# Will this change to a Trainium2 kernel pass its check?

The kernel runs 3 model parts in a row (stable3, qwenmoe, mobilellm) on the 8 cores of one Trainium2 chip. It is written with Tile and Bass and kept as a source tree under src/, which a build step joins into one file. The check builds it, runs it in the instruction-level simulator with the race detector on, and compares the outputs with a reference. The source before the change passes.

## The change

~~~diff
--- a/src/common/arena.py
+++ b/src/common/arena.py
@@ -3,12 +3,12 @@
 from src.common.kit import BF16, F32
 FIXED = {
     "tab32": ([128, WIDTH], F32), "tab16": ([128, WIDTH], BF16), "place": ([128, 4, 96], BF16), "minus_half": ([128, 12], F32),
-    "gain2": ([128, 512], BF16), "gates": ([128, 4, 96], F32), "ga": ([128, 2], F32), "gm": ([128, 2], F32), "turn": ([128, 128], BF16),
+    "gain2": ([128, 512], BF16), "gates": ([128, 4, 96], F32), "ga": ([72, 2], F32), "gm": ([128, 2], F32), "turn": ([128, 128], BF16),
     "stat": ([128, 64], F32),
     "x_all": ([96, 2560], BF16), "hid1": ([128, 7, 96], BF16), "y0": ([128, 512], BF16), "hid2": ([128, 12, 96], BF16),
     "ss2_row": ([1, 12], F32), "ss2_all": ([8, 12], F32), "var2": ([8, 12], F32), "r2_own": ([8, 12], F32), "part_o": ([96, 512], BF16),
-    "got2": ([96, 2048], BF16), "got_o": ([96, 512], BF16), "y1b": ([64, 448], BF16), "y0r": ([32, 512], BF16),
-    "xt": ([128, 2, 48], BF16), "xg": ([128, 2, 48], BF16), "sq3": ([128, 2, 48], F32),
+    "got2": ([96, 896], BF16), "gots": ([96, 4, 144], BF16), "y1r": ([48, 2, 144], BF16), "got_o": ([96, 512], BF16), "y1b": ([64, 448], BF16), "y0r": ([32, 512], BF16),
+    "xt": ([128, 2, 48], BF16), "xg": ([72, 2, 48], BF16), "x32": ([72, 2, 48], F32), "sq3": ([72, 2, 48], F32),
     "p": ([128, 193], F32), "pb": ([128, 193], BF16), "pt": ([96, 2, 128], BF16), "dg": ([128, 120], BF16), "pn": ([6, 120], BF16),
     "mt": ([128, 9, 6], BF16), "x2": ([128, 2, 48], F32), "sq4": ([128, 2, 48], F32), "pay": ([128, 2, 48], BF16),
     "ss_row": ([1, 48], F32), "rdiag": ([48, 48], F32), "r4": ([128, 48], F32), "gate4": ([128, 144], F32), "up4": ([128, 144], F32),
@@ -35,7 +35,7 @@
         "got1": (0, [96, 2048], BF16),
         "part_a0": (0, [112, 576], BF16), "part_a1": (1152, [112, 576], BF16), "part_b": (2304, [96, 896], BF16),
     },
-    "tokens": {"ht2": (0, [128, 8, 192], BF16), "y1a": (0, [96, 384], BF16), "part4": (768, [112, 576], BF16)},
+    "tokens": {"ht2": (0, [128, 8, 192], BF16), "part4": (768, [112, 576], BF16)},
 }
 RING = 118 * 1024
 def size_of(shape, dtype):
--- a/src/common/exchange.py
+++ b/src/common/exchange.py
@@ -1,12 +1,12 @@
 import concourse.bass as bass
 from concourse.engine_type import EngineType
 from concourse.replica_groups import get_cc_xor_peer_info
-from src.common.halves import HALF, HIGH, landing, owners_piece
+from src.common.halves import landing, owners_piece
 from src.common.kit import CORES, F32
 from src.mobilellm.config import LOWER, UPPER
 LANDINGS = {
-    "y0 parts": ("got1",), "h2": ("ht2", "ss2_all"), "y1 parts": ("gotf",), "qkv parts": ("gq",), "row parts": ("got2",), "mix": ("mt_all",),
-    "h4": ("h4a", "h4b"), "h4 sums": ("ss_all",), "rows": ("out0", "out1"), "rest parts": ("got2", "got_o"), "mlp parts": ("got4",),
+    "y0 parts": ("got1",), "h2": ("ht2", "ss2_all"), "y1 parts": ("gotf",), "qkv parts": ("gq",), "second parts": ("gots",), "mix": ("mt_all",),
+    "h4": ("h4a", "h4b"), "h4 sums": ("ss_all",), "y0 rows": ("out0",), "y1 rows": ("out1",), "rest parts": ("got2", "got_o"), "mlp parts": ("got4",),
     "rest rows": ("out0b", "out1b"), "y2 rows": ("out2",),
 }
 class Exchange:
--- a/src/common/outputs.py
+++ b/src/common/outputs.py
@@ -8,4 +8,13 @@
         mm = fold(kit, ps, kit.c16["fold12"][:96, :], [mem[got][:, first + width * n:first + width * n + width] for n in range(blocks)], width)
         shown = deal(kit, [(pe, pe.inc(mm), mem[name][:], ps[:32 * blocks, 0:width])])
         ends(sec, shown, mem[name], mem[got], mem["tab16"], ps)
+def mine(kit, name, gots, bank):
+    mem, pe = kit.mem, kit.lines["pe"]
+    with section(kit, f"rows_{name}") as sec:
+        for n, got in enumerate(gots):
+            for r in range(4):
+                mm = kit.nc.tensor.matmul(mem.bank[bank][:48, 144 * n:144 * n + 144], lhsT=kit.c16["twice48"][:96, :], rhs=mem[got][:, r, :],
+                                          start=n == r == 0, stop=r == 3, skip_group_check=True)
+        shown = deal(kit, [(pe, pe.inc(mm), mem[name][:].rearrange("p n f -> p (n f)"), mem.bank[bank][:48, 0:144 * len(gots)])])
+        ends(sec, shown, mem[name], *(mem[got] for got in gots), mem["tab16"], mem.bank[bank])
 
--- a/src/common/vectors.py
+++ b/src/common/vectors.py
@@ -2,6 +2,7 @@
 from src.common.kit import ALU, ds
 from src.common.lines import section
 SPREAD, TURN, GATES = 0, 1, 2
+GAINS = ((0, 72), (72, 72), (144, 128), (272, 16))
 def load(kit):
     nc, ins, mem, small = kit.nc, kit.ins, kit.mem, kit.lines["small"]
     rows = mem["rows"]
@@ -19,8 +20,7 @@
     nc, mem, pool = kit.nc, kit.mem, kit.lines["pool"]
     for ap in (kit.c32["ones"], kit.c16["ones"]):
         pool.inc(nc.gpsimd.memset(ap, 1.0))
-    for name in ("ga", "gm"):
-        pool.inc(nc.gpsimd.memset(mem[name][:], 0.0))
+    pool.inc(nc.gpsimd.memset(mem["gm"][:], 0.0))
     pool.wait(nc.gpsimd, pool.inc(nc.gpsimd.memset(mem["place32"][:], 0.0)))
     core = nc.gpsimd.partition_id()
     for n in range(4):
@@ -34,10 +34,8 @@
         lines["small"].wait(nc.tensor, lines["small"].total)
         first = pe.inc(nc.tensor.matmul(bank[SPREAD][:], lhsT=c16["spread4"][:4, :], rhs=rows[0:4, 0:512], start=True, stop=True))
         one = c16["ident"][0:1, 0:1]
-        for v in range(2):
-            for i, (at, n) in enumerate(((0, 128), (128, 16))):
-                at += 512 + 144 * v
-                nc.tensor.matmul(bank[TURN][:n, 64 + 2 * v + i:65 + 2 * v + i], lhsT=rows[0:1, at:at + n], rhs=one, start=True, stop=True)
+        for c, (at, n) in enumerate(GAINS):
+            nc.tensor.matmul(bank[TURN][:n, 64 + c:65 + c], lhsT=rows[0:1, 512 + at:512 + at + n], rhs=one, start=True, stop=True)
         second = pe.inc(nc.tensor.matmul(bank[TURN][:, 0:64], lhsT=c16["ones"][0:1, :], rhs=rows[0:1, 800:864], start=True, stop=True))
         for e in range(3):
             mm = nc.tensor.matmul(bank[GATES][:, 96 * e:96 * e + 96], lhsT=mem["gates_in"][:, e:e + 1].broadcast_to([96, 128]),
@@ -52,9 +50,8 @@
             made = nc.vector.tensor_tensor(out=parts[:, k].rearrange("p (n f) -> p n f", n=4), in0=c32[name].rearrange("p (n f) -> p n f", n=4),
                                            in1=angle, op=ALU.mult)
         made = dve.inc(made)
-        for v, name in enumerate(("ga", "gm")):
-            for i, n in enumerate((128, 16)):
-                nc.vector.tensor_copy(out=mem[name][:n, i:i + 1], in_=bank[TURN][:n, 64 + 2 * v + i:65 + 2 * v + i])
+        for c, (at, n) in enumerate(GAINS):
+            nc.vector.tensor_copy(out=mem[("ga", "gm")[c // 2]][:n, c % 2:c % 2 + 1], in_=bank[TURN][:n, 64 + c:65 + c])
         dve.wait(nc.vector, made)
         dve.inc(nc.vector.tensor_tensor(out=mem["turn"][:], in0=parts[:, 0], in1=parts[:, 1], op=ALU.add))
         pe.wait(nc.scalar, third)
--- a/src/mobilellm/config.py
+++ b/src/mobilellm/config.py
@@ -11,6 +11,7 @@
     return 32 * (i // BAND) + 6 * (i % BAND)
 HID = 3
 ROWS_MINE = [(0, 128), (128, 16)]
+EVEN = 72
 PROJECT = (0, 1, 2)
 UPPER = 64
 SUMS = 960
@@ -20,18 +21,16 @@
 SPARE = 2
 KEY_FLIP = (0, 1)
 QK, V, SS, FLIP, ROT, SCORES, MIX, PN = (0, 3), 1, 2, 4, 7, 0, 2, 1
-def both(ap):
-    return ap[:, 0:128].rearrange("p (i t) -> p i t", i=2)[:, :, 0:48]
+def both(ap, rows=128):
+    return ap[:rows, 0:128].rearrange("p (i t) -> p i t", i=2)[:, :, 0:48]
 def loads_project(ins):
     def pieces(t):
-        out = []
-        for i, (first, rows) in enumerate(ROWS_MINE):
-            at = 0
-            for name, width in (("q", D), ("k", 384), ("v", 384)):
-                out.append((t[:rows, i, at:at + width], ins[f"mobilellm_w_{name}"][first:first + rows, :]))
-                at += width
+        out, at = [], 0
+        for name, width in (("q", D), ("k", 384), ("v", 384)):
+            out.append((t[:, :, at:at + width], ins[f"mobilellm_w_{name}"].rearrange("(i p) n -> p i n", i=2)))
+            at += width
         return out
-    return [Load("mo_qkv", [128, 2, 1920], pieces)]
+    return [Load("mo_qkv", [EVEN, 2, 1920], pieces)]
 def loads_past(ins, name):
     src = ins[f"mobilellm_{name}_past"].rearrange("b g (p h) e -> p (b g) (h e)", h=2)
     return [Load(f"mo_{name}", [96, 36, 128], lambda t: [(t[:], src)])]
@@ -45,5 +44,5 @@
         main, rest = w[:, 0:128].rearrange("r p n -> p r n"), w[:, 128:MINE]
         out.append(Load(f"mo_{name}", [128, TILES, 384], lambda t, main=main, rest=rest: [(t[:, 0:8, :], main), (t[:, 8, :], rest)]))
     wd = ins["mobilellm_w_down"].rearrange("(k p) n -> p k n", p=128)
-    return out + [Load("mo_down", [128, HID, D], lambda t: [(t[..., a:a + 384], wd[..., a:a + 384]) for a in (0, 384, 768)])]
+    return out + [Load("mo_down", [128, HID, D], lambda t: [(t[:], wd)])]
 
--- a/src/mobilellm/project.py
+++ b/src/mobilellm/project.py
@@ -3,20 +3,23 @@
 from src.common.lines import section
 from src.common.products import along
 from src.common.warm import warm
-from src.mobilellm.config import D, PROJECT, ROWS_MINE, SPARE, SQ, SUMS, UPPER, XT, both
+from src.mobilellm.config import D, EVEN, PROJECT, ROWS_MINE, SPARE, SQ, SUMS, UPPER, XT, both
+def added(kit, at, tiles):
+    mem, mm = kit.mem, None
+    for i, (first, rows) in enumerate(tiles):
+        for r in range(4):
+            mm = kit.nc.tensor.matmul(mem.bank[XT][:rows, at + 64 * i:at + 64 * i + 48], lhsT=mem["gotf"][:, r, first:first + rows],
+                                      rhs=kit.c16["twice48"][:96, :], start=r == 0, stop=r == 3)
+    return mm
 def features(kit):
     nc, mem, pe, dve = kit.nc, kit.mem, kit.lines["pe"], kit.lines["dve"]
-    xt, xg, sq, sums = mem["xt"], mem["xg"], mem["sq3"], both(mem.bank[XT])
-    for i, (first, rows) in enumerate(ROWS_MINE):
-        for r in range(4):
-            mm = nc.tensor.matmul(mem.bank[XT][:rows, 64 * i:64 * i + 48], lhsT=mem["gotf"][:, r, first:first + rows],
-                                  rhs=kit.c16["twice48"][:96, :], start=r == 0, stop=r == 3)
-    folded = pe.inc(mm)
-    pe.wait(nc.vector, folded)
-    gain = mem["ga"][:].rearrange("p (i o) -> p i o", o=1).broadcast_to([128, 2, 48])
+    xg, sq, x32 = mem["xg"], mem["sq3"], mem["x32"]
+    sums = both(mem.bank[XT], EVEN)
+    pe.wait(nc.vector, pe.inc(added(kit, 0, [(0, EVEN), (EVEN, EVEN)])))
+    gain = mem["ga"][:].rearrange("p (i o) -> p i o", o=1).broadcast_to([EVEN, 2, 48])
     scaled = dve.inc(nc.vector.tensor_tensor(out=xg[:], in0=sums, in1=gain, op=ALU.mult))
-    dve.wait(nc.vector, dve.inc(nc.vector.tensor_copy(out=xt[:], in_=sums)))
-    return folded, scaled, dve.inc(nc.vector.tensor_tensor(out=sq[:], in0=xt[:], in1=xt[:], op=ALU.mult))
+    dve.wait(nc.vector, dve.inc(nc.vector.tensor_copy(out=x32[:], in_=sums)))
+    return scaled, dve.inc(nc.vector.tensor_tensor(out=sq[:], in0=x32[:], in1=x32[:], op=ALU.mult))
 def products(kit, scaled, squared):
     nc, mem, pe, dve, stream = kit.nc, kit.mem, kit.lines["pe"], kit.lines["dve"], kit.stream
     w = stream.wait(nc.tensor, "mo_qkv")
@@ -25,33 +28,35 @@
     for c, b in enumerate(PROJECT):
         if c == 2:
             dve.wait(nc.tensor, squared)
-            for i, (first, rows) in enumerate(ROWS_MINE):
-                mms = along(kit, [mem.bank[SQ][:48, 0:1]], mem["sq3"][:rows, i, :], [kit.c32["ones"][:rows, 0:1]], i == 0, i == 1)
+            for i in range(2):
+                mms = along(kit, [mem.bank[SQ][:48, 0:1]], mem["sq3"][:, i, :], [kit.c32["ones"][:EVEN, 0:1]], i == 0, i == 1)
             summed = pe.inc(mms[-1])
-        for i, (first, rows) in enumerate(ROWS_MINE):
+        for i in range(2):
             width = 384 if c < 2 else 192
             for g in range(2):
                 at = 768 * c + width * g
-                rhs = w[:rows, i, at:at + width]
+                rhs = w[:, i, at:at + width]
                 if at < D:
                     rhs = rhs.rearrange("p (g h e) -> p h g e", g=2, h=3)
-                mm = nc.tensor.matmul(mem.bank[b][UPPER * g:UPPER * g + 48, 0:width], lhsT=mem["xg"][:rows, i, :], rhs=rhs, start=i == 0, stop=i == 1,
+                mm = nc.tensor.matmul(mem.bank[b][UPPER * g:UPPER * g + 48, 0:width], lhsT=mem["xg"][:, i, :], rhs=rhs, start=i == 0, stop=i == 1,
                                       skip_group_check=True, tile_position=(0, UPPER * g))
         done.append((pe, pe.inc(mm)) if c < 2 else (kit.lines["freed"], stream.count_of("mo_qkv")))
     stream.free(mm, "mo_qkv")
     return done, (pe, summed)
 def run(kit, upto):
-    mem, stream = kit.mem, kit.stream
+    mem, stream, pe = kit.mem, kit.stream, kit.lines["pe"]
     pq = mem["pq"]
     with section(kit, "mo_project") as sec:
-        folded, scaled, squared = features(kit)
-        warm(kit, SPARE, 4)
+        scaled, squared = features(kit)
+        warm(kit, SPARE, 2)
         done, sums = products(kit, scaled, squared)
+        x_added = pe.inc(added(kit, 128, ROWS_MINE))
         jobs = [(*at, pq[:, 384 * c:384 * c + width], mem.bank[b][:112, 0:width]) for c, (at, b, width) in enumerate(zip(done, PROJECT, (384, 384, 192)))]
         shown = deal(kit, jobs[:2])
         shown += deal(kit, [(*sums, pq[:48, SUMS:SUMS + 2].bitcast(F32), mem.bank[SQ][:48, 0:1])], "act")
         shown += deal(kit, jobs[2:])
         stream.issue(upto, hold=shown)
-        ends(sec, shown, *(mem[t] for t in ("gotf", "xt", "xg", "sq3", "pq", "ga", "gain2", "tab16", "tab32")),
+        shown += deal(kit, [(pe, x_added, mem["xt"][:], both(mem.bank[XT][:, 128:]))])
+        ends(sec, shown, *(mem[t] for t in ("gotf", "xt", "xg", "x32", "sq3", "pq", "ga", "gain2", "tab16", "tab32")),
              *(mem.bank[b] for b in (*PROJECT, XT)))
 
--- a/src/qwenmoe/config.py
+++ b/src/qwenmoe/config.py
@@ -25,13 +25,11 @@
                 out.append(Load(f"qw_{name}{e}{h}", [128, STEP, J * F], lambda t, src=src: [(t[:], src)]))
     return out
 def loads_down(ins, part):
-    first, end, cuts = {"a": (0, A, ((0, A),)), "b": (A, D, ((0, 512), (512, D - A)))}[part]
+    first, end = {"a": (0, A), "b": (A, D)}[part]
     out = []
     for e in range(EXPERTS):
         w = matrix(ins, "down", e)[:, first:end]
         main, tail = w[0:256].rearrange("(k p) n -> p k n", p=128), w[256:352]
-        def pieces(t, main=main, tail=tail):
-            return [(dst[..., a:b], src[..., a:b]) for a, b in cuts for dst, src in ((t[:, 0:2, :], main), (t[:96, 2, :], tail))]
-        out.append(Load(f"qw_down_{part}{e}", [128, 3, end - first], pieces))
+        out.append(Load(f"qw_down_{part}{e}", [128, 3, end - first], lambda t, main=main, tail=tail: [(t[:, 0:2, :], main), (t[:96, 2, :], tail)]))
     return out
 
--- a/src/schedule.py
+++ b/src/schedule.py
@@ -2,7 +2,6 @@
 from src.common import consts, outputs, vectors
 from src.common.arena import Arena
 from src.common.exchange import Exchange, mine_pieces, row_pieces
-from src.common.halves import HALF, HIGH
 from src.common.kit import Kit
 from src.common.lines import Line, section
 from src.common.stream import Stream
@@ -39,6 +38,7 @@
     vectors.spread(kit)
     head.run(kit)
     x.at("h2").slots_to_all(mem["ht2"], mem["h2t"], mem["ss2_all"], mem["ss2_row"])
+    x.at("y0 rows").to_rank0(row_pieces(mem["out0"], mem["y0"], 4, 512))
     qwenmoe.run(kit, "qw_down_a3", then="qw_down_b0")
     x.at("y1 parts").halves_to_owners(mem["gotf"], mem["part_a0"], hold=True)
 def third_layer(kit, mem, x):
@@ -46,24 +46,23 @@
     kit.fill = Fill(kit)
     project.run(kit, "qw_down_b3")
     x.at("qkv parts").sequences_to_owners(mem["gq"], mem["pq"])
-    blocks = [(mem["got2"][48 * h:48 * h + 48, HALF * g:HALF * g + HALF], mem[f"part_a{h}"][HIGH * g:HIGH * g + 48]) for h in range(2) for g in range(2)]
-    x.at("row parts").rows_to_owners(*blocks)
+    x.at("second parts").halves_to_owners(mem["gots"], mem["part_a1"])
     keys.run(kit)
     attend.run(kit, "mo_gate")
     x.at("mix").slots_to_all(mem["mt_all"], mem["mt"])
     filled(kit, "mix", 12)
-    outputs.rows(kit, "y1a", "got2", 0, 3, 384, 1)
+    outputs.mine(kit, "y1r", ("gotf", "gots"), 1)
     out.run(kit, "mo_down")
     x.at("h4").mine_to_all(mem["h4a"], mem["h4b"], mem["pay"])
     x.at("h4 sums").row_to_all(mem["ss_all"], mem["ss_row"])
-    x.at("rows").to_rank0(row_pieces(mem["out0"], mem["y0"], 4, 512) + row_pieces(mem["out1"], mem["y1a"], 3, 384))
+    x.at("y1 rows").to_rank0([p for h in range(2) for p in mine_pieces(mem["out1"][48 * h:48 * h + 48], mem["y1r"][:, h, :], MINE)])
     filled(kit, "h4", 14, last=True)
-    x.at("rest parts").rows_to_owners((mem["got2"][:, 1152:2048], mem["part_b"][:]), (mem["got_o"][:], mem["part_o"][:]))
+    x.at("rest parts").rows_to_owners((mem["got2"][:], mem["part_b"][:]), (mem["got_o"][:], mem["part_o"][:]))
     mlp.run(kit)
     x.at("mlp parts").halves_to_owners(mem["got4"], mem["part4"])
     nc.sync.dma_start(out=outs[0][:, 0:2048], in_=mem["out0"][:, 0:2048])
     nc.sync.dma_start(out=outs[1][:, 0:1152], in_=mem["out1"][:])
-    outputs.rows(kit, "y1b", "got2", 1152, 2, 448, 6)
+    outputs.rows(kit, "y1b", "got2", 0, 2, 448, 6)
     outputs.rows(kit, "y0r", "got_o", 0, 1, 512, 7)
     x.at("rest rows").to_rank0(row_pieces(mem["out1b"], mem["y1b"], 2, 448) + row_pieces(mem["out0b"], mem["y0r"], 1, 512))
     finish.run(kit)
--- a/src/stable3/layer.py
+++ b/src/stable3/layer.py
@@ -33,7 +33,7 @@
                 sec.ends(line, line.total, mem.bank[b])
         for name in ("rows", "gates_in"):
             sec.ends(lines["small"], lines["small"].total, mem[name])
-        for name in ("tab16", "tab32", "place32", "ga", "gm"):
+        for name in ("tab16", "tab32", "place32", "gm"):
             sec.ends(pool, pool.total, mem[name])
         sec.ends(lines["place"], lines["place"].total, mem["place32"])
 
~~~

## Review

The change moves the xg product of the third layer's projection to even 72-row tiles, adds the tiles gots, y1r and x32, and splits the row exchange in two. In src/mobilellm/project.py, what fills the XT bank, and what stands around the copy of all 128 rows?

~~~text
$ cat -n src/mobilellm/project.py | sed -n '1,60p'
1	from src.common.evacuate import deal, ends
2	from src.common.kit import ALU, F32
3	from src.common.lines import section
4	from src.common.products import along
5	from src.common.warm import warm
6	from src.mobilellm.config import D, PROJECT, ROWS_MINE, SPARE, SQ, SUMS, UPPER, XT, both
7	def features(kit):
8	    nc, mem, pe, dve = kit.nc, kit.mem, kit.lines["pe"], kit.lines["dve"]
9	    xt, xg, sq, sums = mem["xt"], mem["xg"], mem["sq3"], both(mem.bank[XT])
10	    for i, (first, rows) in enumerate(ROWS_MINE):
11	        for r in range(4):
12	            mm = nc.tensor.matmul(mem.bank[XT][:rows, 64 * i:64 * i + 48], lhsT=mem["gotf"][:, r, first:first + rows],
13	                                  rhs=kit.c16["twice48"][:96, :], start=r == 0, stop=r == 3)
14	    folded = pe.inc(mm)
15	    pe.wait(nc.vector, folded)
16	    gain = mem["ga"][:].rearrange("p (i o) -> p i o", o=1).broadcast_to([128, 2, 48])
17	    scaled = dve.inc(nc.vector.tensor_tensor(out=xg[:], in0=sums, in1=gain, op=ALU.mult))
18	    dve.wait(nc.vector, dve.inc(nc.vector.tensor_copy(out=xt[:], in_=sums)))
19	    return folded, scaled, dve.inc(nc.vector.tensor_tensor(out=sq[:], in0=xt[:], in1=xt[:], op=ALU.mult))
20	def products(kit, scaled, squared):
21	    nc, mem, pe, dve, stream = kit.nc, kit.mem, kit.lines["pe"], kit.lines["dve"], kit.stream
22	    w = stream.wait(nc.tensor, "mo_qkv")
23	    dve.wait(nc.tensor, scaled)
24	    done = []
25	    for c, b in enumerate(PROJECT):
26	        if c == 2:
27	            dve.wait(nc.tensor, squared)
28	            for i, (first, rows) in enumerate(ROWS_MINE):
29	                mms = along(kit, [mem.bank[SQ][:48, 0:1]], mem["sq3"][:rows, i, :], [kit.c32["ones"][:rows, 0:1]], i == 0, i == 1)
30	            summed = pe.inc(mms[-1])
31	        for i, (first, rows) in enumerate(ROWS_MINE):
32	            width = 384 if c < 2 else 192
33	            for g in range(2):
34	                at = 768 * c + width * g
35	                rhs = w[:rows, i, at:at + width]
36	                if at < D:
37	                    rhs = rhs.rearrange("p (g h e) -> p h g e", g=2, h=3)
38	                mm = nc.tensor.matmul(mem.bank[b][UPPER * g:UPPER * g + 48, 0:width], lhsT=mem["xg"][:rows, i, :], rhs=rhs, start=i == 0, stop=i == 1,
39	                                      skip_group_check=True, tile_position=(0, UPPER * g))
40	        done.append((pe, pe.inc(mm)) if c < 2 else (kit.lines["freed"], stream.count_of("mo_qkv")))
41	    stream.free(mm, "mo_qkv")
42	    return done, (pe, summed)
43	def run(kit, upto):
44	    mem, stream = kit.mem, kit.stream
45	    pq = mem["pq"]
46	    with section(kit, "mo_project") as sec:
47	        folded, scaled, squared = features(kit)
48	        warm(kit, SPARE, 4)
49	        done, sums = products(kit, scaled, squared)
50	        jobs = [(*at, pq[:, 384 * c:384 * c + width], mem.bank[b][:112, 0:width]) for c, (at, b, width) in enumerate(zip(done, PROJECT, (384, 384, 192)))]
51	        shown = deal(kit, jobs[:2])
52	        shown += deal(kit, [(*sums, pq[:48, SUMS:SUMS + 2].bitcast(F32), mem.bank[SQ][:48, 0:1])], "act")
53	        shown += deal(kit, jobs[2:])
54	        stream.issue(upto, hold=shown)
55	        ends(sec, shown, *(mem[t] for t in ("gotf", "xt", "xg", "sq3", "pq", "ga", "gain2", "tab16", "tab32")),
56	             *(mem.bank[b] for b in (*PROJECT, XT)))
~~~

Which bank numbers do XT, SQ, SPARE and the other names of src/mobilellm/config.py hold, and which of them coincide?

~~~text
$ cat -n src/mobilellm/config.py | sed -n '1,50p'
1	from src.common.stream import Load
2	D, MINE = 1152, 144
3	SEQ, GROUPS, HEADS, E = 6, 6, 3, 64
4	PAIRS = SEQ * GROUPS // 2
5	BAND = 5
6	PITCH = 38
7	KEYS = 193
8	NEW = 96
9	TILES = 9
10	def row_of(i):
11	    return 32 * (i // BAND) + 6 * (i % BAND)
12	HID = 3
13	ROWS_MINE = [(0, 128), (128, 16)]
14	PROJECT = (0, 1, 2)
15	UPPER = 64
16	SUMS = 960
17	LOWER = 962
18	PQ_AT = (0, LOWER, 384, LOWER + 384, 768, LOWER + 768)
19	XT, SQ = 4, 4
20	SPARE = 2
21	KEY_FLIP = (0, 1)
22	QK, V, SS, FLIP, ROT, SCORES, MIX, PN = (0, 3), 1, 2, 4, 7, 0, 2, 1
23	def both(ap):
24	    return ap[:, 0:128].rearrange("p (i t) -> p i t", i=2)[:, :, 0:48]
25	def loads_project(ins):
26	    def pieces(t):
27	        out = []
28	        for i, (first, rows) in enumerate(ROWS_MINE):
29	            at = 0
30	            for name, width in (("q", D), ("k", 384), ("v", 384)):
31	                out.append((t[:rows, i, at:at + width], ins[f"mobilellm_w_{name}"][first:first + rows, :]))
32	                at += width
33	        return out
34	    return [Load("mo_qkv", [128, 2, 1920], pieces)]
35	def loads_past(ins, name):
36	    src = ins[f"mobilellm_{name}_past"].rearrange("b g (p h) e -> p (b g) (h e)", h=2)
37	    return [Load(f"mo_{name}", [96, 36, 128], lambda t: [(t[:], src)])]
38	def loads_out(ins):
39	    src = ins["mobilellm_w_o"].rearrange("(k p) n -> p k n", p=128)
40	    return [Load("mo_o", [128, TILES, MINE], lambda t: [(t[:], src)])]
41	def loads_mlp(ins):
42	    out = []
43	    for name in ("gate", "up"):
44	        w = ins[f"mobilellm_w_{name}"].rearrange("(r f) n -> r f n", f=MINE)
45	        main, rest = w[:, 0:128].rearrange("r p n -> p r n"), w[:, 128:MINE]
46	        out.append(Load(f"mo_{name}", [128, TILES, 384], lambda t, main=main, rest=rest: [(t[:, 0:8, :], main), (t[:, 8, :], rest)]))
47	    wd = ins["mobilellm_w_down"].rearrange("(k p) n -> p k n", p=128)
48	    return out + [Load("mo_down", [128, HID, D], lambda t: [(t[..., a:a + 384], wd[..., a:a + 384]) for a in (0, 384, 768)])]
~~~

XT and SQ are both bank 4, so the change adds matmuls at columns 128 on in bank 4 while the act job reads the sum at column 0. How do docs/ describe the start flag, the accumulate state and two engines in one PSUM bank?

~~~text
$ grep -rnE '[Pp][Ss][Uu][Mm].*(start|bank|accum|zero|clear|pending)|start=|skip_group_check|zero region' docs
(library or docs, not printed)
~~~

The docs lines showed that start clears flags over a whole bank by quadrant, and named the PSUM page for bank collisions. Does lib/concourse check PSUM collisions by bank anywhere in the interpreter or race detector?

~~~text
$ grep -rnE '(psum|PSUM|Psum).{0,60}([Cc]olli|COLLI|same.bank|bank_of|race)|([Cc]olli|race).{0,60}(psum|PSUM)' lib/concourse
(library or docs, not printed)
~~~

The search pointed to lib/concourse/race_detector.pyi line 48 for a rule about two engines in one bank. What exactly does the race detector report for a PE write and another engine's read in the same bank?

~~~text
$ cat -n lib/concourse/race_detector.pyi | sed -n '20,98p'
(library or docs, not printed)
~~~

The detector stub says two engines in one bank and quadrant conflict unless ordered, reads included. With the change, src/mobilellm/project.py has two bank 4 readers dealt after the products, the act copy of the sum and the xt copy. How do deal and ends of src/common/evacuate.py wait, pick engines and increment?

~~~text
$ cat -n src/common/evacuate.py | sed -n '1,60p'
1	def deal(kit, jobs, order="dve act"):
2	    nc = kit.nc
3	    engines = {"dve": (nc.vector, nc.vector.tensor_copy), "act": (nc.scalar, nc.scalar.copy)}
4	    names, out = order.split(), []
5	    for i, (line, count, dst, src) in enumerate(jobs):
6	        name = names[i % len(names)]
7	        eng, copy = engines[name]
8	        line.wait(eng, count)
9	        out.append((kit.lines[name], kit.lines[name].inc(copy(out=dst, in_=src))))
10	    return out
11	def ends(sec, shown, *tensors):
12	    last = {}
13	    for line, count in shown:
14	        last[line] = max(count, last.get(line, 0))
15	    for line, count in last.items():
16	        for t in tensors:
17	            sec.ends(line, count, t)
~~~

deal waits only for its own producer. How do Line.inc, Line.wait, section and ends of src/common/lines.py bind manual instructions to tiles and engines?

~~~text
$ cat -n src/common/lines.py | sed -n '1,70p'
1	from contextlib import contextmanager
2	class Line:
3	    def __init__(self, tc, name):
4	        self.sem = tc.alloc_semaphore(name)
5	        self.name = name
6	        self.total = 0
7	        self.entry = 0
8	    def inc(self, inst, n=1):
9	        inst.then_inc(self.sem, n)
10	        self.total += n
11	        return self.total
12	    def wait(self, engine, count):
13	        engine.wait_ge(self.sem, max(0, count - self.entry))
14	class Section:
15	    def __init__(self):
16	        self.done = {}
17	    def ends(self, line, count, *tensors):
18	        self.done.setdefault((line.sem, count - line.entry), []).extend(t[:] for t in tensors)
19	@contextmanager
20	def section(kit, name):
21	    for line in kit.lines.values():
22	        line.entry = line.total
23	    kit.stream.begin()
24	    sec = Section()
25	    with kit.tc.tile_critical(name=name, done=sec.done):
26	        yield sec
27	        kit.stream.ends(sec)
28	        for line in kit.lines.values():
29	            if line.total > line.entry:
30	                sec.done.setdefault((line.sem, line.total - line.entry), [])
~~~

The sections publish only the tiles given to sec.ends, and lines.py showed that Line.wait adds just the wait named. In src/common/vectors.py, which engine writes ga and gm, on which bank, and who ends ga, once ga has no memset?

~~~text
$ cat -n src/common/vectors.py | sed -n '1,80p'
1	from src.common.consts import MAIN_W, SMALL_W
2	from src.common.kit import ALU, ds
3	from src.common.lines import section
4	SPREAD, TURN, GATES = 0, 1, 2
5	def load(kit):
6	    nc, ins, mem, small = kit.nc, kit.ins, kit.mem, kit.lines["small"]
7	    rows = mem["rows"]
8	    for dst, src in (
9	        (mem["tab32"][:48, MAIN_W:MAIN_W + SMALL_W], kit.tables[1][:, :]),
10	        (rows[0:4, 0:512], ins["qwenmoe_g_m"].rearrange("(n f) -> n f", n=4)),
11	        (rows[0:1, 512:656], ins["mobilellm_g_a"].rearrange("(o f) -> o f", o=1)),
12	        (rows[0:1, 656:800], ins["mobilellm_g_m"].rearrange("(o f) -> o f", o=1)),
13	        (rows[0:1, 800:832], ins["mobilellm_cos"][:, :]),
14	        (rows[0:1, 832:864], ins["mobilellm_sin"][:, :]),
15	        (mem["gates_in"][:], ins["qwenmoe_gates"][:, :]),
16	    ):
17	        small.inc(nc.scalar.dma_start(out=dst, in_=src), 16)
18	def made(kit):
19	    nc, mem, pool = kit.nc, kit.mem, kit.lines["pool"]
20	    for ap in (kit.c32["ones"], kit.c16["ones"]):
21	        pool.inc(nc.gpsimd.memset(ap, 1.0))
22	    for name in ("ga", "gm"):
23	        pool.inc(nc.gpsimd.memset(mem[name][:], 0.0))
24	    pool.wait(nc.gpsimd, pool.inc(nc.gpsimd.memset(mem["place32"][:], 0.0)))
25	    core = nc.gpsimd.partition_id()
26	    for n in range(4):
27	        op = nc.gpsimd.dma_start(out=mem["place32"][32 * n:32 * n + 12, n, :], in_=kit.tables[2][:, ds(42 - core * 6, 96)])
28	        kit.lines["place"].inc(op, 16)
29	def spread(kit):
30	    nc, mem, lines = kit.nc, kit.mem, kit.lines
31	    pe, act, dve, pool = (lines[n] for n in ("pe", "act", "dve", "pool"))
32	    rows, c16, c32, bank = mem["rows"], kit.c16, kit.c32, mem.bank
33	    with section(kit, "vectors") as sec:
34	        lines["small"].wait(nc.tensor, lines["small"].total)
35	        first = pe.inc(nc.tensor.matmul(bank[SPREAD][:], lhsT=c16["spread4"][:4, :], rhs=rows[0:4, 0:512], start=True, stop=True))
36	        one = c16["ident"][0:1, 0:1]
37	        for v in range(2):
38	            for i, (at, n) in enumerate(((0, 128), (128, 16))):
39	                at += 512 + 144 * v
40	                nc.tensor.matmul(bank[TURN][:n, 64 + 2 * v + i:65 + 2 * v + i], lhsT=rows[0:1, at:at + n], rhs=one, start=True, stop=True)
41	        second = pe.inc(nc.tensor.matmul(bank[TURN][:, 0:64], lhsT=c16["ones"][0:1, :], rhs=rows[0:1, 800:864], start=True, stop=True))
42	        for e in range(3):
43	            mm = nc.tensor.matmul(bank[GATES][:, 96 * e:96 * e + 96], lhsT=mem["gates_in"][:, e:e + 1].broadcast_to([96, 128]),
44	                                  rhs=c16["ident"][:96, 0:96], start=True, stop=True)
45	        third = pe.inc(mm)
46	        pe.wait(nc.scalar, first)
47	        act.inc(nc.scalar.copy(out=mem["gain2"][:], in_=bank[SPREAD][:]))
48	        pe.wait(nc.vector, second)
49	        parts = mem["turn_parts"]
50	        for k, name in enumerate(("ident", "lift")):
51	            angle = bank[TURN][:, 32 * k:32 * k + 32].rearrange("p (o f) -> p o f", o=1).broadcast_to([128, 4, 32])
52	            made = nc.vector.tensor_tensor(out=parts[:, k].rearrange("p (n f) -> p n f", n=4), in0=c32[name].rearrange("p (n f) -> p n f", n=4),
53	                                           in1=angle, op=ALU.mult)
54	        made = dve.inc(made)
55	        for v, name in enumerate(("ga", "gm")):
56	            for i, n in enumerate((128, 16)):
57	                nc.vector.tensor_copy(out=mem[name][:n, i:i + 1], in_=bank[TURN][:n, 64 + 2 * v + i:65 + 2 * v + i])
58	        dve.wait(nc.vector, made)
59	        dve.inc(nc.vector.tensor_tensor(out=mem["turn"][:], in0=parts[:, 0], in1=parts[:, 1], op=ALU.add))
60	        pe.wait(nc.scalar, third)
61	        act.inc(nc.scalar.copy(out=mem["gates"][:, 0:3, :].rearrange("p e t -> p (e t)"), in_=bank[GATES][:, 0:288]))
62	        lines["place"].wait(nc.scalar, lines["place"].total)
63	        act.inc(nc.scalar.copy(out=mem["place"][:], in_=mem["place32"][:]))
64	        for line in (act, dve):
65	            for name in ("rows", "gates_in", "gain2", "turn", "turn_parts", "ga", "gm", "gates", "place", "place32", "tab16", "tab32"):
66	                sec.ends(line, line.total, mem[name])
67	            for b in (SPREAD, TURN, GATES):
68	                sec.ends(line, line.total, bank[b])
~~~

vectors.py ends ga on the act and dve lines, so the dropped Pool memset loses no wait of ga. Does the Tile page say that instructions inside a critical section are ordered only by their own waits, also for one PSUM bank?

~~~text
$ grep -rnE 'tile_critical|inside a critical|critical section' docs/trainium-docs/programming-models/02-tile.md
(library or docs, not printed)
~~~

Does src/common/stream.py put any wait on the tensor engine in free, so that x_added comes after the act copy?

~~~text
$ cat -n src/common/stream.py | sed -n '1,75p'
1	from dataclasses import dataclass, field
2	from src.common.arena import RING, size_of
3	from src.common.kit import BF16
4	from src.common.lines import Line
5	SEMS = 16
6	@dataclass
7	class Load:
8	    name: str
9	    shape: list
10	    pieces: object
11	    tensor: object = None
12	    ready: int = 0
13	    line: object = None
14	    after: int = -1
15	    dmas: list = field(default_factory=list)
16	class Stream:
17	    def __init__(self, kit, loads):
18	        self.kit, self.loads, self.issued, self.released = kit, loads, 0, 0
19	        self.by_name = {ld.name: ld for ld in loads}
20	        self.lines = [Line(kit.tc, f"load{i}") for i in range(SEMS)]
21	        for line in self.lines:
22	            kit.lines[line.name] = line
23	        self.freed = kit.lines["freed"] = Line(kit.tc, "freed")
24	        self.plan()
25	    def plan(self):
26	        at, spans, counts = 0, [], [0] * SEMS
27	        for i, ld in enumerate(self.loads):
28	            n = size_of(ld.shape, BF16)
29	            if at + n > RING:
30	                at = 0
31	            ld.tensor = self.kit.mem.put(f"w{i}", ld.shape, BF16, self.kit.mem.ring_at + at)
32	            ld.after = max([i - SEMS] + [k for k, (a, b) in enumerate(spans) if a < at + n and at < b])
33	            spans.append((at, at + n))
34	            at += n
35	            ld.line, ld.dmas = self.lines[i % SEMS], ld.pieces(ld.tensor)
36	            counts[i % SEMS] += 16 * len(ld.dmas)
37	            ld.ready = counts[i % SEMS]
38	        for i in range(1, len(self.loads)):
39	            self.loads[i].after = max(self.loads[i].after, self.loads[i - 1].after)
40	    def issue(self, upto, hold=None):
41	        sync = self.kit.nc.sync
42	        for line, count in hold or ():
43	            line.wait(sync, count)
44	        last = self.loads.index(self.by_name[upto])
45	        while self.issued <= last:
46	            ld = self.loads[self.issued]
47	            if ld.after >= 0:
48	                self.freed.wait(sync, ld.after + 1)
49	            for dst, src in ld.dmas:
50	                count = ld.line.inc(sync.dma_start(out=dst, in_=src), 16)
51	            assert count == ld.ready
52	            self.issued += 1
53	    def wait(self, engine, name):
54	        ld = self.by_name[name]
55	        ld.line.wait(engine, ld.ready)
56	        return ld.tensor
57	    def free(self, inst, name):
58	        assert self.loads[self.released].name == name, (name, self.loads[self.released].name)
59	        self.released += 1
60	        self.freed.inc(inst)
61	    def count_of(self, name):
62	        return self.loads.index(self.by_name[name]) + 1
63	    def begin(self):
64	        self.first = self.released, self.issued
65	    def ends(self, sec):
66	        for i in range(self.first[0], self.released):
67	            sec.ends(self.freed, i + 1, self.loads[i].tensor)
68	        for ld in self.loads[max(self.released, self.first[1]):self.issued]:
69	            sec.ends(ld.line, ld.ready, ld.tensor)
~~~

stream.free puts no wait on the tensor engine. Do along of src/common/products.py and its neighbours put any wait on the tensor engine between the sum and the later fold?

~~~text
$ cat -n src/common/products.py | sed -n '1,40p'
1	def across(kit, spots, weights, tokens, first, last):
2	    mm = None
3	    for spot, w in zip(spots, weights):
4	        mm = kit.nc.tensor.matmul(spot.ap, lhsT=w, rhs=tokens, start=first and spot.opens, stop=last, skip_group_check=True)
5	    return mm
6	class Spot:
7	    def __init__(self, bank, rows, at, width=96):
8	        self.ap, self.opens = bank[:rows, at:at + width], at == 0
9	def along(kit, outs, hidden, rows, start, stop):
10	    return [kit.nc.tensor.matmul(out, lhsT=hidden, rhs=row, start=start, stop=stop, skip_group_check=True) for out, row in zip(outs, rows)]
11	def fold(kit, bank, sel, parts, width, opens=True):
12	    mm = None
13	    for n, part in enumerate(parts):
14	        mm = kit.nc.tensor.matmul(bank[32 * n:32 * n + 32, 0:width], lhsT=sel, rhs=part, start=opens, stop=True, tile_position=(0, 32 * n))
15	    return mm
~~~

along adds no wait. The grep pointed to docs/trainium-docs/programming-models/02-tile.md lines 118 and 140: is a section with done a raw body, with ordering solely from its waits?

~~~text
$ cat -n docs/trainium-docs/programming-models/02-tile.md | sed -n '116,172p'
(library or docs, not printed)
~~~

The detector stub says two engines in one bank and quadrant conflict unless ordered, and ordering the instructions of a critical body among themselves is the kernel's task. Does the check report that conflict on bank 4?

## Verdict

1. The change computes xg from two 72-row tiles. It puts a fold for xt behind products in project.run, into columns 128 on of bank XT. XT and SQ are both bank 4 (config.py line 19).
2. Before, both folds were read by the vector engine before the SQ matmul wrote bank 4, since PE waits for squared (project.py line 27). The act copy of the sum came last in the bank.
3. Now added(kit, 128, ROWS_MINE) follows products on PE. Neither along nor stream.free adds a PE wait, and added has none. The act copy of bank 4 rows 0 to 47 waits only for summed (evacuate.py line 8). PE writes rows 0 to 127 of that bank without waiting for the act read. The later vector copy of xt also waits only for x_added, so two reads are unordered too. Among the instructions of this critical body the kernel sets the order, and the detector enforces bank by quadrant. This weighs most and fires.
4. Closed: start clears flags, not data; ga is ended by the act and dve lines (vectors.py lines 64 to 66).
5. Open, weighed lower: the read of rows 16 to 127 of columns 192 to 239 in bank 4.

Forecast: data race.

## The check

~~~text
tile_stack_stable3_qwenmoe_mobilellm.py: 40 modules, 1464 lines
E   concourse.bass_interp.WorkerRaceCondition: Worker process crashed during simulation: 1 (exit code 1), 2 (exit code 1), 3 (exit code 1), 4 (exit code 1), 5 (exit code 1), 6 (exit code 1), 7 (exit code 1), 8 (exit code 1)
E   Worker 1 raised bass_rust.PsumBankConflict: PSUM bank conflict (core 0): Activation READ(bank4) and the earlier PE WRITE(bank4) both use PSUM bank 4, partitions 0-31, and nothing orders them: the earlier instruction is PE instruction #882 and engine Activation is only synchronized with PE instructions through #875. Two engines may not access one 2048-byte PSUM bank within the same 32-partition quadrant at the same time, reads included and whether or not their bytes overlap (here partitions 0-127 on PE and 0-47 on Activation): the bank is one single-ported RAM per partition and the hardware does not arbitrate. On trn2 the NEFF runs to completion and NRT reports TRAINIUM_NC_ERROR_TYPE_PSUM_COLLISION (NRT_EXEC_COMPLETED_WITH_ERR, code 1004), a colliding read can return corrupted data and a colliding Activation or DVE write is mostly dropped; measured for every pairing of a PE write, an Activation read or write and a DVE read or write in one block, clean across quadrants and across banks. Order the two with a semaphore wait, or put them on different banks. (neuron-cc's scheduler fenc
E   Prior Instruction I-1870 :  PE Matmult out=[dt.float32@bank4_set+128:[[512, 128], [1, 48]]] in=[dt.bfloat16@timed_kernel/tab16_95_set+422:[[1174, 96], [1, 48]], dt.bfloat16@timed_kernel/gotf_140_set+288:[[576, 96], [1, 128]]] start_tensor_calc=False stop_tensor_calc=False tile_size=(128, 128) tile_position=(0, 0)  layer=timed_kernel
E   Current Instruction I-1881 : ACT TensorCopy wait:S[pe]>=26 out=[dt.float32@timed_kernel/pq_158_set+480:[[481, 48], [1, 1]]] in=[dt.float32@bank4_set:[[512, 48], [1, 1]]]  update:S[act]++1 layer=timed_kernel
E   Prior WRITE AP: PhysicalAccessPattern(ap=[[512, 128], [1, 48]], offset=128, dtype=dt.float32, dynamic_ap_info=None, memref='bank4', memsetref='bank4_set', shape_register=None, bass_ap=None)
E   Current READ AP: PhysicalAccessPattern(ap=[[512, 48], [1, 1]], offset=0, dtype=dt.float32, dynamic_ap_info=None, memref='bank4', memsetref='bank4_set', shape_register=None, bass_ap=None)
E   Prior Instruction Traceback:
E     File "test_sim_stack_stable3_qwenmoe_mobilellm.py", line 1161, in test_tile_stack_stable3_qwenmoe_mobilellm
E       _rtest()
E     File "test_sim_stack_stable3_qwenmoe_mobilellm.py", line 867, in test_tile_stack_stable3_qwenmoe_mobilellm
E       _ret = tile_stack_stable3_qwenmoe_mobilellm_kernel(tc, ins, outs)
E     File "src/main.py:6, in tile_stack_stable3_qwenmoe_mobilellm_kernel
E       schedule__run(tc, ins, outs)
E     File "src/schedule.py:33, in schedule__run
E       schedule__third_layer(kit, mem, x)
E     File "src/schedule.py:47, in schedule__third_layer
E       mobilellm_project__run(kit, "qw_down_b3")
E     File "src/mobilellm/project.py:53, in mobilellm_project__run
E       x_added = pe.inc(mobilellm_project__added(kit, 128, mobilellm_config__ROWS_MINE))
E     File "src/mobilellm/project.py:11, in mobilellm_project__added
E       mm = kit.nc.tensor.matmul(mem.bank[mobilellm_config__XT][:rows, at + 64 * i:at + 64 * i + 48], lhsT=mem["gotf"][:, r, first:first + rows],
E   Current Instruction Traceback:
E     File "test_sim_stack_stable3_qwenmoe_mobilellm.py", line 1161, in test_tile_stack_stable3_qwenmoe_mobilellm
E       _rtest()
E     File "test_sim_stack_stable3_qwenmoe_mobilellm.py", line 867, in test_tile_stack_stable3_qwenmoe_mobilellm
E       _ret = tile_stack_stable3_qwenmoe_mobilellm_kernel(tc, ins, outs)
E     File "src/main.py:6, in tile_stack_stable3_qwenmoe_mobilellm_kernel
E       schedule__run(tc, ins, outs)
E     File "src/schedule.py:33, in schedule__run
E       schedule__third_layer(kit, mem, x)
E     File "src/schedule.py:47, in schedule__third_layer
E       mobilellm_project__run(kit, "qw_down_b3")
E     File "src/mobilellm/project.py:56, in mobilellm_project__run
E       shown += common_evacuate__deal(kit, [(*sums, pq[:48, mobilellm_config__SUMS:mobilellm_config__SUMS + 2].bitcast(common_kit__F32), mem.bank[mobilellm_config__SQ][:48, 0:1])], "act")
E     File "src/common/evacuate.py:9, in common_evacuate__deal
E       out.append((kit.lines[name], kit.lines[name].inc(copy(out=dst, in_=src))))
E   (The other workers' errors are in this exception's `raised`, and on stderr.)
1 failed
~~~

## Finding the cause

The check answered yes: the act read at column 0 of bank 4 and the PE write at column 128 have no order. A read of rows 16 to 127 in columns 192 to 239 remains open. Which src/ lines write banks through FLIP, and with what shapes?

~~~text
$ grep -rnE 'FLIP|transpose|DOWN\[|DOWN_A' src
src/qwenmoe/down.py:3:from src.qwenmoe.config import B, DOWN_A, DOWN_B, EXPERTS, HID
src/qwenmoe/down.py:12:    mem, banks = kit.mem, DOWN_A[half]
src/qwenmoe/down.py:26:                mm = beside(kit, spot(kit, DOWN_A[half], b, g), g, mem["hid2"][:HID[m], 3 * e + m, 48 * half:48 * half + 48],
src/qwenmoe/config.py:8:FOLD, SUM, FLIP = (0, 1), 2, (3, 4)
src/qwenmoe/config.py:15:DOWN_A, DOWN_B = ((4, 5), (6, 7)), (5, 6)
src/qwenmoe/layer.py:6:from src.qwenmoe.config import DOWN_A, EXPERTS
src/qwenmoe/layer.py:24:        first = halves.store(kit, DOWN_A[0], down.matmuls_a(kit, 0, hid[1:]), mem["part_a0"])
src/qwenmoe/layer.py:27:        shown = halves.store(kit, DOWN_A[1], down.matmuls_a(kit, 1, hid[1:]), mem["part_a1"])
src/qwenmoe/layer.py:31:        ends(sec, first, mem["part_a0"], *(mem.bank[b] for b in DOWN_A[0]))
src/qwenmoe/layer.py:33:                                            "var2", "r2_own", "r2_cols", "minus_half")), *(mem.bank[b] for b in range(8) if b not in DOWN_A[0]))
src/qwenmoe/head.py:6:from src.qwenmoe.config import FLIP, FOLD, SUM
src/qwenmoe/head.py:25:        for c, (b, name) in enumerate(zip(FLIP, ("dve", "act"))):
src/qwenmoe/head.py:35:             *(mem.bank[b] for b in (*FOLD, SUM, *FLIP)))
src/stable3/down.py:20:    return deal(kit, [(line, count, mem["part1"][:, 512 * n:512 * n + 512], mem.bank[DOWN[n]][:96, :]) for n, (line, count) in enumerate(done)],
src/stable3/norm.py:5:from src.stable3.config import CHUNKS, FLIP, J, VEC
src/stable3/norm.py:47:        op, ps = flip(kit, FLIP[c % 4], [z[:, 512 * c + j:512 * c + 512:J] for j in range(J)], 96)
src/stable3/config.py:7:FLIP = (4, 5, 6, 7)
src/mobilellm/queries.py:6:from src.mobilellm.config import FLIP, NEW, PQ_AT, QK, ROT, SCORES, SEQ, SS, SUMS, V
src/mobilellm/queries.py:31:    op, ps = flip(kit, FLIP, [qk[:, 128 * j:128 * j + 128] for j in range(3)], 128)
src/mobilellm/config.py:22:KEY_FLIP = (0, 1)
src/mobilellm/config.py:23:QK, V, SS, FLIP, ROT, SCORES, MIX, PN = (0, 3), 1, 2, 4, 7, 0, 2, 1
src/mobilellm/mlp.py:59:        warm(kit, DOWN[0], 1)
src/mobilellm/attend.py:4:from src.mobilellm.config import E, FLIP, MIX, PAIRS, PN, QK, ROT, SCORES, SEQ, SS, V, row_of
src/mobilellm/attend.py:44:        ends(sec, mixed, *(mem[t] for t in names), *(mem.bank[b] for b in {*QK, V, SS, FLIP, ROT, SCORES, MIX, PN}))
src/mobilellm/softmax.py:5:from src.mobilellm.config import BAND, FLIP, KEYS, NEW, PAIRS, PITCH, PN, ROT, SCORES, SEQ
src/mobilellm/softmax.py:42:    op, ps = flip(kit, FLIP, [mem["pb"][:, (NEW + 1) * s:(NEW + 1) * s + 96] for s in range(2)], 128)
src/mobilellm/keys.py:4:from src.mobilellm.config import E, KEY_FLIP, NEW, PAIRS
src/mobilellm/keys.py:12:            ps = mem.bank[KEY_FLIP[n % 2]][:].bitcast(BF16)
src/mobilellm/keys.py:19:                        op = nc.tensor.transpose(ps[64 * g:64 * g + 64, at:at + 96], raw[:, 2 * i + g, E * half:E * half + E],
src/mobilellm/keys.py:30:        ends(sec, shown, mem["kt"], mem["tab16"], *(mem.bank[b] for b in KEY_FLIP))
src/common/flip.py:8:        op = kit.nc.tensor.transpose(ps[:cols, at:at + width], view, kit.c16["ident"][:rows, 0:width])
~~~

The conflict message settles the order on bank 4. What do the qwenmoe head lines write into banks 3 and 4, in which rows and columns, before the projection?

~~~text
$ cat -n src/qwenmoe/head.py | sed -n '1,40p'
1	from src.common.evacuate import deal, ends
2	from src.common.flip import flip
3	from src.common.kit import ACT, ALU
4	from src.common.lines import section
5	from src.common.products import fold
6	from src.qwenmoe.config import FLIP, FOLD, SUM
7	def run(kit):
8	    nc, mem, lines = kit.nc, kit.mem, kit.lines
9	    pe, act, dve = (lines[n] for n in ("pe", "act", "dve"))
10	    st, y0, h = mem["stat"], mem["y0"], mem["h2"]
11	    with section(kit, "qw_head") as sec:
12	        jobs = []
13	        for half, b in enumerate(FOLD):
14	            parts = [mem["got1"][:, 512 * n + 256 * half:512 * n + 256 * half + 256] for n in range(4)]
15	            mm = fold(kit, mem.bank[b], kit.c16["fold12"][:96, :], parts, 256)
16	            jobs.append((pe, pe.inc(mm), y0[:, 256 * half:256 * half + 256], mem.bank[b][:, 0:256]))
17	        copied = deal(kit, jobs)
18	        for line, count in copied:
19	            line.wait(nc.vector, count)
20	            line.wait(nc.scalar, count)
21	        gained = dve.inc(nc.vector.tensor_tensor(out=h[:], in0=y0[:], in1=mem["gain2"][:], op=ALU.mult))
22	        squares = act.inc(nc.scalar.activation(out=mem["sq2"][:], in_=y0[:], func=ACT.Square, accum_out=st[:, 40:41]))
23	        dve.wait(nc.tensor, gained)
24	        shown = []
25	        for c, (b, name) in enumerate(zip(FLIP, ("dve", "act"))):
26	            op, ps = flip(kit, b, [h[:, 256 * c + j:256 * c + 256:2] for j in range(2)], 128)
27	            flipped = pe.inc(op)
28	            dst = mem["h2t"][:].rearrange("p (n j) t -> p j n t", n=4)[:, 2 * c:2 * c + 2]
29	            src = ps[:, 0:256].rearrange("p (j n t) -> p j n t", j=2, n=4)[:, :, :, 0:12]
30	            shown += deal(kit, [(pe, flipped, dst[:, j], src[:, j]) for j in range(2)], name)
31	        act.wait(nc.tensor, squares)
32	        summed = pe.inc(nc.tensor.matmul(mem.bank[SUM][0:1, 0:12], lhsT=st[:, 40:41], rhs=kit.c32["same32"][:, 0:12], start=True, stop=True))
33	        shown += deal(kit, [(pe, summed, mem["ss2_row"][:], mem.bank[SUM][0:1, 0:12])])
34	        ends(sec, shown, *(mem[t] for t in ("got1", "sq2", "stat", "y0", "h2", "h2t", "tab16", "tab32", "gain2", "ss2_row")),
35	             *(mem.bank[b] for b in (*FOLD, SUM, *FLIP)))
~~~

The conflict message names PE and Activation, and a wait of PE on act needs the act line. Which lines of src/ have the tensor engine wait on act or dve inside a section, as a pattern to follow?

~~~text
$ grep -rnE 'wait\(nc\.tensor|wait\(kit\.nc\.tensor' src
src/qwenmoe/down.py:21:        w = stream.wait(nc.tensor, load)
src/qwenmoe/down.py:22:        kit.lines["dve"].wait(nc.tensor, hid_ready[e])
src/qwenmoe/experts.py:9:        line.wait(nc.tensor, count)
src/qwenmoe/experts.py:14:            w = stream.wait(nc.tensor, load)
src/qwenmoe/layer.py:29:            line.wait(nc.tensor, count)
src/qwenmoe/head.py:23:        dve.wait(nc.tensor, gained)
src/qwenmoe/head.py:31:        act.wait(nc.tensor, squares)
src/qwenmoe/scale.py:13:    dve.wait(nc.tensor, ready)
src/qwenmoe/fill.py:20:        w = kit.stream.wait(kit.nc.tensor, f"qw_down_b{e}")
src/stable3/down.py:11:        w = stream.wait(nc.tensor, f"st_down{d}")
src/stable3/down.py:13:            kit.lines["dve"].wait(nc.tensor, hid_ready[i])
src/stable3/norm.py:10:    kit.lines["vin"].wait(nc.tensor, 32)
src/stable3/norm.py:13:    act.wait(nc.tensor, made)
src/stable3/norm.py:44:        dve.wait(nc.tensor, zs[c])
src/stable3/norm.py:46:            ready[0][0].wait(nc.tensor, ready[0][1])
src/stable3/rest.py:11:    w = kit.stream.wait(kit.nc.tensor, "st_rest")
src/stable3/gate_up.py:12:            w = stream.wait(nc.tensor, load)
src/stable3/gate_up.py:15:                line.wait(nc.tensor, count)
src/mobilellm/queries.py:30:        line.wait(nc.tensor, count)
src/mobilellm/queries.py:35:    dve.wait(nc.tensor, flipped)
src/mobilellm/mlp.py:23:        w = stream.wait(nc.tensor, f"mo_{name}")
src/mobilellm/mlp.py:30:            kit.lines["dve"].wait(nc.tensor, diag)
src/mobilellm/mlp.py:44:    w = stream.wait(nc.tensor, "mo_down")
src/mobilellm/mlp.py:45:    kit.lines["dve"].wait(nc.tensor, hid)
src/mobilellm/project.py:25:    w = stream.wait(nc.tensor, "mo_qkv")
src/mobilellm/project.py:26:    dve.wait(nc.tensor, scaled)
src/mobilellm/project.py:30:            dve.wait(nc.tensor, squared)
src/mobilellm/attend.py:7:    v = stream.wait(nc.tensor, "mo_v")
src/mobilellm/attend.py:8:    shown[0][0].wait(nc.tensor, shown[0][1])
src/mobilellm/attend.py:16:    shown[1][0].wait(nc.tensor, shown[1][1])
src/mobilellm/softmax.py:9:        line.wait(nc.tensor, count)
src/mobilellm/softmax.py:41:    dve.wait(nc.tensor, scaled)
src/mobilellm/softmax.py:44:    dve.wait(nc.tensor, diag)
src/mobilellm/out.py:11:        w = stream.wait(nc.tensor, "mo_o")
src/mobilellm/out.py:25:        act.wait(nc.tensor, squared)
src/mobilellm/keys.py:8:        raw = stream.wait(nc.tensor, "mo_k")
src/mobilellm/keys.py:14:                shown[n - 2][0].wait(nc.tensor, shown[n - 2][1])
src/common/vectors.py:34:        lines["small"].wait(nc.tensor, lines["small"].total)
~~~

The traceback gives lines 53 and 56 of the changed src/mobilellm/project.py for the write and the read. What are the exact lines of run in the file as it stands now, around both?

~~~text
$ cat -n src/mobilellm/project.py | sed -n '1,62p'
1	from src.common.evacuate import deal, ends
2	from src.common.kit import ALU, F32
3	from src.common.lines import section
4	from src.common.products import along
5	from src.common.warm import warm
6	from src.mobilellm.config import D, EVEN, PROJECT, ROWS_MINE, SPARE, SQ, SUMS, UPPER, XT, both
7	def added(kit, at, tiles):
8	    mem, mm = kit.mem, None
9	    for i, (first, rows) in enumerate(tiles):
10	        for r in range(4):
11	            mm = kit.nc.tensor.matmul(mem.bank[XT][:rows, at + 64 * i:at + 64 * i + 48], lhsT=mem["gotf"][:, r, first:first + rows],
12	                                      rhs=kit.c16["twice48"][:96, :], start=r == 0, stop=r == 3)
13	    return mm
14	def features(kit):
15	    nc, mem, pe, dve = kit.nc, kit.mem, kit.lines["pe"], kit.lines["dve"]
16	    xg, sq, x32 = mem["xg"], mem["sq3"], mem["x32"]
17	    sums = both(mem.bank[XT], EVEN)
18	    pe.wait(nc.vector, pe.inc(added(kit, 0, [(0, EVEN), (EVEN, EVEN)])))
19	    gain = mem["ga"][:].rearrange("p (i o) -> p i o", o=1).broadcast_to([EVEN, 2, 48])
20	    scaled = dve.inc(nc.vector.tensor_tensor(out=xg[:], in0=sums, in1=gain, op=ALU.mult))
21	    dve.wait(nc.vector, dve.inc(nc.vector.tensor_copy(out=x32[:], in_=sums)))
22	    return scaled, dve.inc(nc.vector.tensor_tensor(out=sq[:], in0=x32[:], in1=x32[:], op=ALU.mult))
23	def products(kit, scaled, squared):
24	    nc, mem, pe, dve, stream = kit.nc, kit.mem, kit.lines["pe"], kit.lines["dve"], kit.stream
25	    w = stream.wait(nc.tensor, "mo_qkv")
26	    dve.wait(nc.tensor, scaled)
27	    done = []
28	    for c, b in enumerate(PROJECT):
29	        if c == 2:
30	            dve.wait(nc.tensor, squared)
31	            for i in range(2):
32	                mms = along(kit, [mem.bank[SQ][:48, 0:1]], mem["sq3"][:, i, :], [kit.c32["ones"][:EVEN, 0:1]], i == 0, i == 1)
33	            summed = pe.inc(mms[-1])
34	        for i in range(2):
35	            width = 384 if c < 2 else 192
36	            for g in range(2):
37	                at = 768 * c + width * g
38	                rhs = w[:, i, at:at + width]
39	                if at < D:
40	                    rhs = rhs.rearrange("p (g h e) -> p h g e", g=2, h=3)
41	                mm = nc.tensor.matmul(mem.bank[b][UPPER * g:UPPER * g + 48, 0:width], lhsT=mem["xg"][:, i, :], rhs=rhs, start=i == 0, stop=i == 1,
42	                                      skip_group_check=True, tile_position=(0, UPPER * g))
43	        done.append((pe, pe.inc(mm)) if c < 2 else (kit.lines["freed"], stream.count_of("mo_qkv")))
44	    stream.free(mm, "mo_qkv")
45	    return done, (pe, summed)
46	def run(kit, upto):
47	    mem, stream, pe = kit.mem, kit.stream, kit.lines["pe"]
48	    pq = mem["pq"]
49	    with section(kit, "mo_project") as sec:
50	        scaled, squared = features(kit)
51	        warm(kit, SPARE, 2)
52	        done, sums = products(kit, scaled, squared)
53	        x_added = pe.inc(added(kit, 128, ROWS_MINE))
54	        jobs = [(*at, pq[:, 384 * c:384 * c + width], mem.bank[b][:112, 0:width]) for c, (at, b, width) in enumerate(zip(done, PROJECT, (384, 384, 192)))]
55	        shown = deal(kit, jobs[:2])
56	        shown += deal(kit, [(*sums, pq[:48, SUMS:SUMS + 2].bitcast(F32), mem.bank[SQ][:48, 0:1])], "act")
57	        shown += deal(kit, jobs[2:])
58	        stream.issue(upto, hold=shown)
59	        shown += deal(kit, [(pe, x_added, mem["xt"][:], both(mem.bank[XT][:, 128:]))])
60	        ends(sec, shown, *(mem[t] for t in ("gotf", "xt", "xg", "x32", "sq3", "pq", "ga", "gain2", "tab16", "tab32")),
61	             *(mem.bank[b] for b in (*PROJECT, XT)))
~~~

The FLIP lines send bank 4 through flip. How many float columns of the bank does src/common/flip.py fill, set against columns 192 to 239 that the xt copy reads?

~~~text
$ cat -n src/common/flip.py | sed -n '1,20p'
1	from src.common.kit import BF16
2	def flip(kit, bank, views, width, pitch=None):
3	    ps = kit.mem.bank[bank][:].bitcast(BF16)
4	    op = None
5	    for i, view in enumerate(views):
6	        at = (pitch or width) * i
7	        rows, cols = view.shape[0], view.shape[1]
8	        op = kit.nc.tensor.transpose(ps[:cols, at:at + width], view, kit.c16["ident"][:rows, 0:width])
9	    return op, ps
~~~

The wait lines show a shown pair used as a PE wait in attend.py lines 8 and 16. Which rows and columns of bank 4 does src/qwenmoe/down.py write with DOWN_A, so that rows 112 to 127 could have data past column 191?

~~~text
$ cat -n src/qwenmoe/down.py | sed -n '1,45p'
1	from src.common.halves import beside, blocks, spot
2	from src.common.products import along
3	from src.qwenmoe.config import B, DOWN_A, DOWN_B, EXPERTS, HID
4	def pieces(first, width):
5	    out, a = [], first
6	    while a < first + width:
7	        end = min(first + width, (a // 512 + 1) * 512)
8	        out.append((a - first, a // 512, a % 512, end - a))
9	        a = end
10	    return out
11	def seed_a(kit, half):
12	    mem, banks = kit.mem, DOWN_A[half]
13	    for b, g, first in blocks():
14	        for at, n, src, width in pieces(first, 288):
15	            beside(kit, spot(kit, banks, b, g, at, width), g, mem["place"][:, n, 48 * half:48 * half + 48], mem["y0"][:, src:src + width], at == 0, False)
16	def matmuls_a(kit, half, hid_ready):
17	    nc, mem, pe, stream = kit.nc, kit.mem, kit.lines["pe"], kit.stream
18	    done, last = [], half == 1
19	    for e in range(EXPERTS):
20	        load = f"qw_down_a{e}"
21	        w = stream.wait(nc.tensor, load)
22	        kit.lines["dve"].wait(nc.tensor, hid_ready[e])
23	        def some(m, which, stop=False):
24	            mm = None
25	            for b, g, first in which:
26	                mm = beside(kit, spot(kit, DOWN_A[half], b, g), g, mem["hid2"][:HID[m], 3 * e + m, 48 * half:48 * half + 48],
27	                            w[:HID[m], m, first:first + 288], False, stop)
28	            return mm
29	        if e < EXPERTS - 1:
30	            mm = [some(m, blocks()) for m in range(3)][-1]
31	        else:
32	            for b in range(2):
33	                mm = [some(m, blocks()[2 * b:2 * b + 2], m == 2) for m in range(3)][-1]
34	                done += [(kit.lines["freed"], stream.count_of(load))] if last and b else [(pe, pe.inc(mm))]
35	        if last:
36	            stream.free(mm, load)
37	    return done
38	def seed(kit):
39	    mm = None
40	    for bank, (first, width) in zip(DOWN_B, B):
41	        for at, n, src, wide in pieces(first, width):
42	            [mm] = along(kit, [kit.mem.bank[bank][:96, at:at + wide]], kit.mem["place"][:, n, :], [kit.mem["y0"][:, src:src + wide]], at == 0, False)
43	    return mm
~~~

project.py lines 53 to 59 hold the write, the act copy and the xt copy. In src/stable3/norm.py, which shapes does the flip into bank 4 take, and does a write there reach past column 191 in rows 112 to 127?

~~~text
$ cat -n src/stable3/norm.py | sed -n '1,60p'
1	from src.common.consts import MAIN_W, SMALL_W
2	from src.common.flip import flip
3	from src.common.kit import ACT, ALU
4	from src.common.rms import inv_root
5	from src.stable3.config import CHUNKS, FLIP, J, VEC
6	def gains(kit):
7	    nc, mem = kit.nc, kit.mem
8	    pe, act, dve = kit.lines["pe"], kit.lines["act"], kit.lines["dve"]
9	    kit.lines["tab"].wait(nc.scalar, 16)
10	    kit.lines["vin"].wait(nc.tensor, 32)
11	    act.inc(nc.scalar.copy(out=mem["tab16"][:, 0:MAIN_W], in_=mem["tab32"][:, 0:MAIN_W]))
12	    made = act.inc(nc.scalar.mul(kit.c16["eighth"], kit.c32["ident"][:, 0:96], 0.125))
13	    act.wait(nc.tensor, made)
14	    op, ps = flip(kit, VEC, [mem["vec_in"][:, j:512:J] for j in range(J)], 10)
15	    pe.wait(nc.scalar, pe.inc(op))
16	    for v in range(2):
17	        src = ps[:, 0:40].rearrange("p (j v c) -> p v c j", j=J, v=2)[:, v]
18	        op = nc.scalar.copy(out=mem["vec1f"][:, v, :].rearrange("p (c j) -> p c j", j=J), in_=src)
19	    ready = act.inc(op)
20	    kit.lines["small"].wait(nc.scalar, kit.lines["small"].total)
21	    small = slice(MAIN_W, MAIN_W + SMALL_W)
22	    act.inc(nc.scalar.copy(out=mem["tab16"][:48, small], in_=mem["tab32"][:48, small]))
23	    return ready
24	def stats(kit):
25	    nc, dve = kit.nc, kit.lines["dve"]
26	    x, st = kit.mem["x_all"], kit.mem["stat"]
27	    kit.lines["xin"].wait(nc.vector, kit.x_ready)
28	    for c in range(CHUNKS):
29	        last = nc.vector.bn_stats(out=st[:96, 2 + 6 * c:8 + 6 * c], in_=x[:, 512 * c:512 * c + 512])
30	    dve.wait(nc.vector, dve.inc(last))
31	    done = dve.inc(nc.vector.bn_aggr(out=st[:96, 32:34], in_=st[:96, 2:32]))
32	    dve.wait(nc.vector, done)
33	    nc.vector.tensor_scalar(out=st[:96, 0:1], in0=st[:96, 32:33], scalar1=0.0, scalar2=None, op0=ALU.add)
34	    return inv_root(kit, st[:96, 1:2], st[:96, 33:34], st[:96, 34:35], 1)
35	def features(kit, std, vec_ready):
36	    nc, mem = kit.nc, kit.mem
37	    pe, dve, act = kit.lines["pe"], kit.lines["dve"], kit.lines["act"]
38	    x, z, st, ht, vec = mem["x_all"], mem["z1"], mem["stat"], mem["ht1"], mem["vec1f"]
39	    ready = []
40	    kit.lines["pool"].wait(nc.vector, std)
41	    zs = [dve.inc(nc.vector.tensor_scalar(out=z[:, 512 * c:512 * c + 512], in0=x[:, 512 * c:512 * c + 512], scalar1=st[:96, 0:1],
42	                                          scalar2=st[:96, 1:2], op0=ALU.subtract, op1=ALU.mult)) for c in range(CHUNKS)]
43	    for c in range(CHUNKS):
44	        dve.wait(nc.tensor, zs[c])
45	        if c == 4:
46	            ready[0][0].wait(nc.tensor, ready[0][1])
47	        op, ps = flip(kit, FLIP[c % 4], [z[:, 512 * c + j:512 * c + 512:J] for j in range(J)], 96)
48	        flipped = pe.inc(op)
49	        eng, line = ((nc.vector, dve), (nc.scalar, act))[c % 2]
50	        pe.wait(eng, flipped)
51	        if c < 2:
52	            act.wait(eng, vec_ready)
53	        for j in range(J):
54	            k = J * c + j
55	            src = ps[:, 96 * j:96 * j + 96]
56	            if line is dve:
57	                op = nc.vector.tensor_scalar(out=ht[:, k, :], in0=src, scalar1=vec[:, 0, k:k + 1], scalar2=vec[:, 1, k:k + 1],
58	                                             op0=ALU.mult, op1=ALU.add)
59	            else:
60	                op = nc.scalar.activation(out=ht[:, k, :], in_=src, func=ACT.Identity, scale=vec[:, 0, k:k + 1], bias=vec[:, 1, k:k + 1])
~~~

flip.py line 3 and norm.py line 47 fill 4 x 96 bf16, so 192 float columns of all 128 rows, and DOWN_A reaches rows 64 to 111 above. No line read fills rows 112 to 127 past column 191. Do a wait for the act copy and the fold at column 0 pass?

The message names the act read of bank 4, rows 0 to 47, column 0 (project.py line 56), and the PE write at column 128, rows 0 to 127 (lines 53 and 11). Line 53, added by the change, queues the xt fold right behind products. The act copy waits for summed, and PE does not wait for that copy before the fold, so the two have no order and share the bank and the quadrants of rows 0 to 47. The vector copy of xt on line 59 waits for the fold, not for the act copy. The shift to column 128 also makes line 59 read rows 112 to 127 of columns 192 to 239, which none of the writes read so far fills. With PE waiting for the act copy, column 0 is free again, and the fold can lie where it lay before.

~~~diff
--- a/src/mobilellm/project.py
+++ b/src/mobilellm/project.py
@@ -50,13 +50,14 @@
         scaled, squared = features(kit)
         warm(kit, SPARE, 2)
         done, sums = products(kit, scaled, squared)
-        x_added = pe.inc(added(kit, 128, ROWS_MINE))
         jobs = [(*at, pq[:, 384 * c:384 * c + width], mem.bank[b][:112, 0:width]) for c, (at, b, width) in enumerate(zip(done, PROJECT, (384, 384, 192)))]
         shown = deal(kit, jobs[:2])
         shown += deal(kit, [(*sums, pq[:48, SUMS:SUMS + 2].bitcast(F32), mem.bank[SQ][:48, 0:1])], "act")
+        shown[-1][0].wait(kit.nc.tensor, shown[-1][1])
+        x_added = pe.inc(added(kit, 0, ROWS_MINE))
         shown += deal(kit, jobs[2:])
         stream.issue(upto, hold=shown)
-        shown += deal(kit, [(pe, x_added, mem["xt"][:], both(mem.bank[XT][:, 128:]))])
+        shown += deal(kit, [(pe, x_added, mem["xt"][:], both(mem.bank[XT]))])
         ends(sec, shown, *(mem[t] for t in ("gotf", "xt", "xg", "x32", "sq3", "pq", "ga", "gain2", "tab16", "tab32")),
              *(mem.bank[b] for b in (*PROJECT, XT)))
 
~~~

The bank conflict should be gone, since act read, PE fold and vector copy then follow one another, and the xt copy should find written bytes. The kernel likely passes; what remains less sure is the earlier y0 send and the semaphore count, which the failed run did not reach the end of.

~~~text
tile_stack_stable3_qwenmoe_mobilellm.py: 40 modules, 1465 lines
Relative error of output 0 in the simulator: 3.066e-03
Relative error of output 1 in the simulator: 4.716e-03
Relative error of output 2 in the simulator: 6.200e-03
1 passed
~~~

The fix was run again with one part left out at a time (lines of the changed kernel):
- src/mobilellm/project.py:53: needed; without it: E   concourse.bass_interp.WorkerRaceCondition: Worker process crashed during simulation: 2 (exit code 1), 3 (exit code 1), 4 (exit code 1), 5 (exit code 1), 6 (exit code 1), 7 (exit code 1), 8 (exit c
- src/mobilellm/project.py:57: needed; without it: E   NameError: name 'x_added' is not defined
- src/mobilellm/project.py:59: needed; without it: E   AssertionError: relative error 1.208141e+00 > 2e-2 in output 2

## Why

XT and SQ are both bank 4. The changed src/mobilellm/project.py queues the xt fold on PE right after products (line 53), with no PE wait for the act copy of the sum at column 0. Core 0 raised PsumBankConflict for that read and the fold's write at column 128.

The version that passed drops this early fold, makes PE wait for the act copy, then folds at column 0. With the early fold kept beside the rest of the fix, a WorkerRaceCondition returned, its kind cut off. The runs do not isolate the wait: it was left out together with the new fold (NameError).

The check failed where a PE write and an act read of bank 4 had no order; in both sources that passed, each PE write behind another engine's read there, within mo_project, waited for it.

Read before the verdict: src/mobilellm/project.py:1-60, src/mobilellm/config.py:1-50, lib/concourse/race_detector.pyi:20-98, src/common/evacuate.py:1-60, src/common/lines.py:1-70, src/common/vectors.py:1-80, src/common/stream.py:1-75, src/common/products.py:1-40, docs/trainium-docs/programming-models/02-tile.md:116-172.
